# Will this change to a Trainium2 kernel pass its check?

The kernel runs 3 model parts in a row (opt, t5dec, granited) on the 8 cores of one Trainium2 chip. It is written with Tile and Bass and kept as a source tree under src/, which a build step joins into one file. The check builds it, runs it in the instruction-level simulator with the race detector on, and compares the outputs with a reference. The source before the change passes.

## The change

~~~diff
--- a/src/common/exchange.py
+++ b/src/common/exchange.py
@@ -1,5 +1,5 @@
 from src.common.mesh import GROUP
-TINY, SLICE, PARTS = 4.5, 6.5, 8.0
+TINY, SLICE, PARTS = 6.0, 8.0, 11.0
 class Exchange:
     def __init__(self, tc):
         self.tc, self.turn = tc, {}
--- a/src/common/stream.py
+++ b/src/common/stream.py
@@ -3,7 +3,7 @@
 from src.common.mesh import BF16, P
 RATE = 2300.0
 RING = 12
-FIRST = 3.0
+FIRST = 5.0
 @dataclass
 class Load:
     name: str
--- a/src/common/vectors.py
+++ b/src/common/vectors.py
@@ -1,20 +1,27 @@
 from src.common.mesh import BF16, F32, HALF, OWN, P
+from src.common.tasks import after
 class Vectors:
     def __init__(self, cx, sources):
         nc, arena = cx.nc, cx.arena
         n = sum(ap.shape[0] for _, ap in sources)
-        rows = arena.take("vecrows", [n, OWN], BF16)
+        assert n <= P, n
+        self.cx, self.n = cx, n
+        self.rows = rows = arena.take("vecrows", [n, OWN], BF16)
         self.at, at = {}, 0
         for name, ap in sources:
             self.at[name] = at
             nc.scalar.dma_start(out=rows[at : at + ap.shape[0], :], in_=ap)
             at += ap.shape[0]
         self.table = arena.take("vectors", [P, HALF, n], F32)
-        turned = arena.bank("turn", [P, HALF, 64], BF16)
+    def turn(self):
+        cx, n = self.cx, self.n
+        yield after(6.0)
+        turned = cx.arena.bank("turn", [P, HALF, P], BF16)
         for j in range(HALF):
-            nc.tensor.transpose(turned[:, j, 0:n], rows[:, j * P : (j + 1) * P], cx.consts.ident[0:n, 0:n])
-        nc.vector.tensor_copy(self.table, turned[:, :, 0:n])
-        arena.give(rows)
+            cx.nc.tensor.transpose(turned[:, j, 0:n], self.rows[:, j * P : (j + 1) * P], cx.consts.ident[0:n, 0:n])
+        cx.nc.vector.tensor_copy(self.table, turned[:, :, 0:n])
+        cx.arena.give(self.rows)
+        cx.tasks.mark("vectors")
     def pair(self, name, row=0):
         return self.table[:, :, self.at[name] + row]
     def col(self, name, j, row=0):
--- a/src/opt/config.py
+++ b/src/opt/config.py
@@ -6,9 +6,8 @@
 UP_TILES = UP // P
 EPS = 1e-5
 SHARDS = {
-    "opt_x": (None, SPLIT),
     "opt_w_down": (None, SPLIT, None),
-    **{f"opt_{n}": (None, SPLIT) for n in ("g_a", "b_a", "b_q", "b_k", "b_v", "b_o", "g_m", "b_m", "b_up", "b_down")},
+    **{f"opt_{n}": (None, SPLIT) for n in ("b_q", "b_k", "b_v", "b_o", "g_m", "b_m", "b_up", "b_down")},
     **{f"opt_w_{n}": (None, None, SPLIT) for n in ("q", "k", "v", "o", "up")},
 }
 
--- a/src/opt/entry.py
+++ b/src/opt/entry.py
@@ -1,17 +1,60 @@
-from src.common.mesh import BF16, F32, HALF, OWN, P
-from src.opt.config import CHUNKS
-def load_rows(cx):
-    rows = []
-    for c in range(CHUNKS):
-        rows.append(cx.arena.take("xrows", [P, OWN], BF16))
-        cx.nc.sync.dma_start(out=rows[c], in_=cx.ins["opt_x"][c * P : (c + 1) * P, :])
-    return rows
-def turn_rows(cx, rows):
-    turned = cx.arena.bank("turn", [P, HALF, P], BF16)
-    for j in range(HALF):
-        cx.nc.tensor.transpose(turned[:, j, :], rows[:, j * P : (j + 1) * P], cx.consts.ident)
-    x = cx.arena.take("x", [P, HALF, P], F32)
-    cx.nc.vector.tensor_copy(x, turned)
-    cx.arena.give(rows)
-    return x
+from concourse import bass
+from src.common.layernorm import inverse_root
+from src.common.mesh import ACT, ALU, BF16, D, F32, HALF, KT, OWN, P
+from src.common.tasks import after, need, work
+from src.opt.config import CHUNKS, EPS
+STATS = 512
+class Prompt:
+    def __init__(self, cx):
+        nc, x = cx.nc, cx.ins["opt_x"]
+        self.cx = cx
+        self.rows = [cx.arena.take("xrows", [P, D], BF16) for _ in range(CHUNKS)]
+        self.own = cx.arena.take("xown", [P, CHUNKS, OWN], BF16)
+        for c in range(CHUNKS):
+            queue = nc.scalar if c else nc.sync
+            queue.dma_start(out=self.rows[c], in_=x[c * P : (c + 1) * P, :])
+        mine = x[:, bass.ds(nc.sync.partition_id() * OWN, OWN)]
+        nc.sync.dma_start(out=self.own, in_=mine.rearrange("(c p) f -> p c f", p=P))
+        self.left = CHUNKS
+    def slice(self, c):
+        cx = self.cx
+        turned = cx.arena.bank("turn", [P, HALF, P], BF16)
+        for j in range(HALF):
+            cx.nc.tensor.transpose(turned[:, j, :], self.own[:, c, j * P : (j + 1) * P], cx.consts.ident)
+        x = cx.arena.take("x", [P, HALF, P], F32)
+        cx.nc.vector.tensor_copy(x, turned)
+        self.left -= 1
+        if not self.left:
+            cx.arena.give(self.own)
+        return x
+    def norm(self, c):
+        cx = self.cx
+        nc, arena = cx.nc, cx.arena
+        rows = self.rows[c]
+        stats, moments, scale = arena.take("stats", [P, D // STATS, 6]), arena.take("moments", [P, 2]), arena.take("scale", [P, 1])
+        for n in range(D // STATS):
+            nc.vector.bn_stats(stats[:, n, :], rows[:, n * STATS : (n + 1) * STATS])
+        nc.vector.bn_aggr(moments, stats.rearrange("p n s -> p (n s)"))
+        inverse_root(cx, scale, moments[:, 1:2], EPS)
+        flat = arena.take("flat", [P, KT, P], BF16)
+        nc.vector.tensor_scalar(flat.rearrange("p k f -> p (k f)"), rows, moments[:, 0:1], scale, ALU.subtract, ALU.mult)
+        arena.give(rows, stats, moments, scale)
+        yield after(4.0)
+        yield need("vectors")
+        h = arena.take("h", [P, KT, P], BF16)
+        for half in range(2):
+            tp = arena.bank("turn", [P, 8, P], BF16)
+            for k in range(8):
+                nc.tensor.transpose(tp[:, k, :], flat[:, 8 * half + k, :], cx.consts.ident)
+            for k in range(8):
+                at = 8 * half + k
+                gain, bias = (cx.vec.col(n, at % HALF, at // HALF) for n in ("opt_g_first", "opt_b_first"))
+                if k % 2:
+                    nc.scalar.activation(h[:, at, :], tp[:, k, :], ACT.Identity, scale=gain, bias=bias)
+                else:
+                    nc.vector.tensor_scalar(h[:, at, :], tp[:, k, :], gain, bias, ALU.mult, ALU.add)
+            yield work(0.6)
+        arena.give(flat)
+        yield after(1.0)
+        return h
 
--- a/src/opt/layer.py
+++ b/src/opt/layer.py
@@ -1,16 +1,15 @@
 from src.common.mesh import BF16, HALF, OWN, P
 from src.common.output import store_rows
 from src.opt.config import CHUNKS, LAYERS, TOKENS
-from src.opt.entry import turn_rows
 from src.opt.ffn import feed_forward
 from src.opt.selfattn import self_attention
 def stores(cx):
     return [(cx.arena.take("keys", [P, HALF, TOKENS], BF16), cx.arena.take("vals", [P, CHUNKS, OWN], BF16)) for _ in range(LAYERS)]
-def chunk(cx, c, rows, layers):
+def chunk(cx, c, prompt, layers):
     lane = f"chunk{c}"
-    x = turn_rows(cx, rows)
+    x = prompt.slice(c)
     for i in range(LAYERS):
-        yield from self_attention(cx, i, c, x, layers[i], lane)
+        yield from self_attention(cx, i, c, x, layers[i], lane, prompt)
         yield from feed_forward(cx, i, x, lane)
     y = cx.arena.take("y", x.shape, BF16)
     cx.nc.vector.tensor_copy(y, x)
--- a/src/opt/plan.py
+++ b/src/opt/plan.py
@@ -1,12 +1,17 @@
+from concourse import bass
 from src.common.mesh import OWN
 from src.common.plans import column_blocks
-from src.opt.config import CHUNKS
+from src.opt.config import CHUNKS, LAYERS
 def loads(ins, i):
     out = []
     for n in ("q", "k", "v", "o", "up", "down"):
         out += column_blocks(f"opt{i}{n}", ins[f"opt_w_{n}"][i], CHUNKS)
     return out
-def vectors(ins):
-    out = [(f"opt_{n}", ins[f"opt_{n}"][:, :]) for n in ("g_a", "b_a", "b_q", "b_k", "b_v", "b_o", "g_m", "b_m", "b_down")]
+def vectors(cx):
+    ins = cx.ins
+    own = bass.ds(cx.nc.scalar.partition_id() * OWN, OWN)
+    out = [(f"opt_{n}_first", ins[f"opt_{n}_a"][0:1, :].rearrange("i (r f) -> (i r) f", f=OWN)) for n in "gb"]
+    out += [(f"opt_{n}_a", ins[f"opt_{n}_a"][1:LAYERS, own]) for n in "gb"]
+    out += [(f"opt_{n}", ins[f"opt_{n}"][:, :]) for n in ("b_q", "b_k", "b_v", "b_o", "g_m", "b_m", "b_down")]
     return out + [("opt_b_up", ins["opt_b_up"][:, :].rearrange("i (r f) -> (i r) f", f=OWN))]
 
--- a/src/opt/selfattn.py
+++ b/src/opt/selfattn.py
@@ -25,10 +25,15 @@
     cx.tasks.mark(f"opt{i}keys{c}")
     yield work(32 * MM)
     return q
-def self_attention(cx, i, c, x, store, lane):
+def self_attention(cx, i, c, x, store, lane, prompt):
     nc, arena, vec = cx.nc, cx.arena, cx.vec
-    recv = yield from layer_norm(cx, x, lambda j: vec.col("opt_g_a", j, i), lambda j: vec.col("opt_b_a", j, i), EPS, lane)
-    q = yield from project_heads(cx, i, c, gathered(recv, P), store)
+    if i == 0:
+        recv = yield from prompt.norm(c)
+        h = lambda k: recv[:, k, :]
+    else:
+        recv = yield from layer_norm(cx, x, lambda j: vec.col("opt_g_a", j, i - 1), lambda j: vec.col("opt_b_a", j, i - 1), EPS, lane)
+        h = gathered(recv, P)
+    q = yield from project_heads(cx, i, c, h, store)
     arena.give(recv)
     yield need(*(f"opt{i}keys{b}" for b in range(c + 1)))
     keys, vals = store
--- a/src/schedule.py
+++ b/src/schedule.py
@@ -10,10 +10,10 @@
 from src.granited import plan as granited_plan
 from src.granited.cache import Caches
 from src.granited.config import LAYERS as GRANITED_LAYERS
-from src.opt import entry as opt_entry
 from src.opt import layer as opt_layer
 from src.opt import plan as opt_plan
 from src.opt.config import CHUNKS
+from src.opt.entry import Prompt
 from src.t5dec import layer as t5dec_layer
 from src.t5dec import plan as t5dec_plan
 from src.t5dec.memory import Memory
@@ -23,8 +23,8 @@
     for i in range(GRANITED_LAYERS):
         loads += granited_plan.loads(ins, i)
     return loads
-def first_chunk(cx, rows, stores, memory, caches):
-    y0 = yield from opt_layer.chunk(cx, 0, rows, stores)
+def first_chunk(cx, prompt, stores, memory, caches):
+    y0 = yield from opt_layer.chunk(cx, 0, prompt, stores)
     y1 = yield from t5dec_layer.layer(cx, y0, memory, "chunk0")
     yield from granited_layer.layers(cx, y1, caches, "chunk0")
 def run(tc, ins, outs, stack):
@@ -32,15 +32,16 @@
     cx.arena = Arena(tc, stack)
     cx.exchange = Exchange(tc)
     with tc.manual_schedule(engines={ENGINE.PE}):
-        rows = opt_entry.load_rows(cx)
+        prompt = Prompt(cx)
         cx.consts = Consts(cx.nc, cx.arena)
-        cx.vec = Vectors(cx, [*opt_plan.vectors(ins), *t5dec_plan.vectors(ins), *granited_plan.vectors(ins)])
+        cx.vec = Vectors(cx, [*opt_plan.vectors(cx), *t5dec_plan.vectors(ins), *granited_plan.vectors(ins)])
         cx.stream = Stream(tc, cx.arena, all_loads(ins))
         cx.tasks = Chooser(cx.stream)
+        cx.tasks.add("vectors", cx.vec.turn(), -1)
         stores, memory, caches = opt_layer.stores(cx), Memory(cx), Caches()
-        cx.tasks.add("chunk0", first_chunk(cx, rows[0], stores, memory, caches), 0)
+        cx.tasks.add("chunk0", first_chunk(cx, prompt, stores, memory, caches), 0)
         for c in range(1, CHUNKS):
-            cx.tasks.add(f"chunk{c}", opt_layer.chunk(cx, c, rows[c], stores), c)
+            cx.tasks.add(f"chunk{c}", opt_layer.chunk(cx, c, prompt, stores), c)
         cx.tasks.add("memory", memory.steps(cx), 5)
         cx.tasks.add("caches", caches.steps(cx), 10)
         cx.tasks.run()
~~~

## Review

The diff moves the transpose of the vector table into a task named "vectors", which ends with cx.tasks.mark and is awaited through need("vectors"). Which lines of src/ define after, need, mark and add, and which use need and the table readers vec.col and vec.pair?

~~~text
$ grep -rnE 'def (after|need|work|mark|add|run)\b|vec\.(col|pair|row|table|at)|need\(|Vectors' src
src/schedule.py:8:from src.common.vectors import Vectors
src/schedule.py:30:def run(tc, ins, outs, stack):
src/schedule.py:37:        cx.vec = Vectors(cx, [*opt_plan.vectors(ins), *t5dec_plan.vectors(ins), *granited_plan.vectors(ins)])
src/common/down.py:7:        yield need(f"{name}{d}", f"{name}{d + 1}")
src/common/vectors.py:2:class Vectors:
src/common/gated_ffn.py:20:            yield need(load)
src/common/tasks.py:7:def work(us):
src/common/tasks.py:9:def after(us):
src/common/tasks.py:11:def need(*names):
src/common/tasks.py:24:    def add(self, name, steps, rank):
src/common/tasks.py:26:    def mark(self, event):
src/common/tasks.py:39:    def run(self):
src/t5dec/layer.py:12:    yield from gated_ffn(cx, x, lambda j: cx.vec.col("t5dec_g_m", j), "t5", HID_TILES, EPS, gelu_tanh, 1.0, lane)
src/t5dec/attn.py:10:    yield need(name)
src/t5dec/attn.py:25:    yield need(name)
src/t5dec/attn.py:34:    recv = yield from gather_scaled(cx, x, lambda j: cx.vec.col("t5dec_g_a", j), lane)
src/t5dec/attn.py:40:    yield need("t5v0")
src/t5dec/attn.py:52:    recv = yield from gather_scaled(cx, x, lambda j: cx.vec.col("t5dec_g_c", j), lane)
src/t5dec/attn.py:56:    yield need("memory")
src/t5dec/memory.py:15:        yield need("t5ck0", "t5cv0", f"t5mem{b}")
src/opt/selfattn.py:14:        yield need(f"opt{i}{name}0")
src/opt/selfattn.py:18:        nc.vector.tensor_tensor(out, acc, over(vec.pair(f"opt_b_{name}", i), P), ALU.add)
src/opt/selfattn.py:20:    yield need(f"opt{i}v0")
src/opt/selfattn.py:30:    recv = yield from layer_norm(cx, x, lambda j: vec.col("opt_g_a", j, i), lambda j: vec.col("opt_b_a", j, i), EPS, lane)
src/opt/selfattn.py:33:    yield need(*(f"opt{i}keys{b}" for b in range(c + 1)))
src/opt/selfattn.py:37:    nc.vector.tensor_tensor(send, mix, over(vec.pair("opt_b_v", i), P), ALU.add)
src/opt/selfattn.py:43:    yield need(f"opt{i}o0")
src/opt/selfattn.py:48:    add_rows(cx, x, acc, lambda j: vec.col("opt_b_o", j, i))
src/opt/ffn.py:12:        yield need(name)
src/opt/ffn.py:17:            bias = cx.vec.col("opt_b_up", j, i * UP_TILES // HALF + u)
src/opt/ffn.py:26:    recv = yield from layer_norm(cx, x, lambda j: vec.col("opt_g_m", j, i), lambda j: vec.col("opt_b_m", j, i), EPS, lane)
src/opt/ffn.py:31:    add_rows(cx, x, acc, lambda j: vec.col("opt_b_down", j, i))
src/granited/layer.py:15:        yield need(f"gr{i}keys")
src/granited/layer.py:18:        yield from gated_ffn(cx, x, lambda j: cx.vec.col("granited_g_m", j, i), f"gr{i}", HID_TILES, EPS, silu, SHARE, lane)
src/granited/attn.py:26:        recv = yield from gather_scaled(cx, x, lambda j: cx.vec.col("granited_g_a", j, layer), lane)
src/granited/attn.py:29:        yield need(name + "q0", name + "k0")
src/granited/attn.py:38:        yield need(name + "v0")
src/granited/attn.py:114:        yield need(f"gr{layer}vc")
src/granited/attn.py:135:        yield need(name)
src/granited/cache.py:9:            yield need(f"gr{i}kc")
(43 lines in all)
~~~

The grep put after, need, mark, add and run in src/common/tasks.py lines 7 to 39, and showed table readers in src/opt, src/t5dec and src/granited, with src/opt/selfattn.py line 18 reading opt_b_ columns after the layer norm. How does run choose among ready tasks, what clock does after use, does rank -1 matter, and what happens when no task is ready?

~~~text
$ cat -n src/common/tasks.py | sed -n '1,75p'
1	from dataclasses import dataclass, field
2	@dataclass
3	class Step:
4	    cost: float = 0.0
5	    delay: float = 0.0
6	    need: tuple = ()
7	def work(us):
8	    return Step(cost=us)
9	def after(us):
10	    return Step(delay=us)
11	def need(*names):
12	    return Step(need=names)
13	@dataclass
14	class Task:
15	    name: str
16	    steps: object
17	    rank: int
18	    ready: float = 0.0
19	    need: tuple = field(default_factory=tuple)
20	class Chooser:
21	    def __init__(self, stream):
22	        self.stream, self.tasks, self.events, self.clock = stream, [], set(), 0.0
23	        self.log = []
24	    def add(self, name, steps, rank):
25	        self.tasks.append(Task(name, steps, rank, self.clock))
26	    def mark(self, event):
27	        self.events.add(event)
28	    def when(self, task):
29	        at = task.ready
30	        for name in task.need:
31	            if name in self.stream.names:
32	                there = self.stream.expected(name)
33	                if there is None:
34	                    return None
35	                at = max(at, there)
36	            elif name not in self.events:
37	                return None
38	        return at
39	    def run(self):
40	        self.stream.fill(self.clock)
41	        while self.tasks:
42	            times = [(t, self.when(t)) for t in self.tasks]
43	            times = [(t, at) for t, at in times if at is not None]
44	            assert times, f"no task can go on: {[(t.name, t.need) for t in self.tasks]}"
45	            ready = [t for t, at in times if at <= self.clock]
46	            if not ready:
47	                self.clock = min(at for _, at in times)
48	                continue
49	            task = min(ready, key=lambda t: t.rank)
50	            task.need = ()
51	            try:
52	                step = next(task.steps)
53	            except StopIteration:
54	                self.tasks.remove(task)
55	                self.log.append((self.clock, task.name, "end"))
56	                continue
57	            self.clock += step.cost
58	            task.ready, task.need = self.clock + step.delay, step.need
59	            self.stream.fill(self.clock)
~~~

Chooser.run answers: line 49 picks the lowest rank among ready tasks, the clock is a build-time estimate, and line 44 asserts if nothing can go on, so need("vectors") orders table readers at build time. The diff drops the layer_norm before the attention of layer 0, whose exchange may have also ordered later exchanges. How does src/common/exchange.py choose its streams and wait for arrivals?

~~~text
$ cat -n src/common/exchange.py | sed -n '1,80p'
1	from src.common.mesh import GROUP
2	TINY, SLICE, PARTS = 4.5, 6.5, 8.0
3	class Exchange:
4	    def __init__(self, tc):
5	        self.tc, self.turn = tc, {}
6	    def send(self, out, mine, lane, **pattern):
7	        tc = self.tc
8	        turn = self.turn[lane] = 1 - self.turn.get(lane, 1)
9	        with tc.collective(replica_groups=GROUP, shared_outs=[out], sems=1, stream=f"{lane}{turn}") as cc:
10	            (recv,) = cc.sems
11	            inc = cc.remote_dma_broadcast_einops(out, mine, remote_sem=recv, **pattern)
12	            cc.wait_inc(recv, inc, acquire=[out])
13	    def gather(self, out, mine, lane, pattern="R p f -> S p R f"):
14	        self.send(out, mine, lane, repeat=pattern)
15	    def scatter(self, out, parts, lane, pattern="R p S f -> S p R f"):
16	        self.send(out, parts, lane, rearrange=pattern)
~~~

Exchange.send takes two streams per lane in alternation (line 8 and 9) and calls wait_inc with acquire=[out]; line 9 also names the receiving tile in shared_outs, and what that guards is not shown in those lines. Which lines of src/common do the exchanges and take "turn", "scale" and other arena tiles, and which give them back?

~~~text
$ grep -rnE 'exchange\.(gather|scatter|send)|arena\.(bank|take|give|share|shared)|(^| )(bank|take|give)\(' src/common
src/common/gates.py:8:    tmp = cx.arena.take("gatetmp", g.shape)
src/common/gates.py:12:    cx.arena.give(tmp)
src/common/gates.py:15:    tmp, square = cx.arena.take("gatetmp", g.shape), cx.arena.take("gatetmp", g.shape)
src/common/gates.py:23:    cx.arena.give(tmp, square)
src/common/down.py:5:    part = cx.arena.take("part", [P, 16, t], BF16)
src/common/down.py:8:        acc = cx.arena.bank("acc", [P, 4, t])
src/common/down.py:17:    cx.arena.give(hid)
src/common/output.py:7:    turned = arena.bank("turn", [t, HALF, P], BF16)
src/common/output.py:10:    mine = arena.take("mine", [t, OWN], BF16)
src/common/output.py:12:    rows = arena.take("outrows", [t, CORES, OWN], BF16)
src/common/output.py:13:    cx.exchange.gather(rows, mine, lane)
src/common/output.py:14:    arena.give(mine)
src/common/output.py:17:    arena.give(rows)
src/common/arena.py:15:    def take(self, size, oldest):
src/common/arena.py:25:    def give(self, start, size):
src/common/arena.py:45:    def take(self, name, shape, dtype=F32, zone="work"):
src/common/arena.py:55:    def give(self, *tiles):
src/common/arena.py:59:    def bank(self, kind, shape, dtype=F32):
src/common/rmsnorm.py:8:    send = arena.take("send", [P, (HALF + 1) * t], BF16)
src/common/rmsnorm.py:9:    square = arena.take("square", [P, HALF, t])
src/common/rmsnorm.py:14:    recv = arena.take("recv", [P, CORES, (HALF + 1) * t], BF16)
src/common/rmsnorm.py:15:    cx.exchange.gather(recv, send, lane)
src/common/rmsnorm.py:16:    arena.give(send, square)
src/common/rmsnorm.py:21:    mean = cx.arena.bank("stat", [P, t])
src/common/rmsnorm.py:24:    row = cx.arena.take("scale", [P, t])
src/common/rmsnorm.py:29:    mean = cx.arena.bank("stat", [t, 1])
src/common/rmsnorm.py:32:    col = cx.arena.take("column", [t, 1])
src/common/stream.py:30:            load.tile = self.arena.take("w_" + load.name, [P, *load.shape], BF16, "weights")
src/common/stream.py:50:            self.arena.give(load.tile)
src/common/consts.py:5:        take = arena.take
src/common/consts.py:6:        scratch = take("scratch", [P, P], F32)
src/common/consts.py:8:        self.ident32 = take("ident32", [P, P], F32)
src/common/consts.py:10:        self.ident = take("ident", [P, P], BF16)
src/common/consts.py:12:        self.causal = take("causal", [P, P], BF16)
src/common/consts.py:13:        tri = take("scratch", [P, P], F32)
src/common/consts.py:17:        self.ones_col = take("ones_col", [P, 1], F32)
src/common/consts.py:19:        self.ones16 = take("ones16", [P, 1], BF16)
src/common/consts.py:21:        self.mean = take("mean", [P, P], BF16)
src/common/consts.py:25:            self.eps[value] = take("eps", [P, 1], F32)
src/common/consts.py:27:        arena.give(scratch, tri)
(78 lines in all)
~~~

The diff uses class Arena through arena.take and arena.bank. Where is Arena defined, and which further lines in src/ mention opt_g_a, opt_b_a, opt_x, the function layer_norm, inverse_root or partition_id that the diff changes or newly calls?

~~~text
$ grep -rnE 'class Arena|opt_g_a|opt_b_a|opt_x|def layer_norm|def inverse_root|partition_id|SHARDS|class Consts' src
src/main.py:7:    return {**opt_config.SHARDS, **t5dec_config.SHARDS, **granited_config.SHARDS}
src/common/arena.py:36:class Arena:
src/common/consts.py:3:class Consts:
src/common/layernorm.py:4:def inverse_root(cx, out, variance, eps):
src/common/layernorm.py:28:def layer_norm(cx, x, gain, bias, eps, lane):
src/t5dec/config.py:8:SHARDS = {
src/opt/selfattn.py:30:    recv = yield from layer_norm(cx, x, lambda j: vec.col("opt_g_a", j, i), lambda j: vec.col("opt_b_a", j, i), EPS, lane)
src/opt/config.py:8:SHARDS = {
src/opt/config.py:9:    "opt_x": (None, SPLIT),
src/opt/entry.py:7:        cx.nc.sync.dma_start(out=rows[c], in_=cx.ins["opt_x"][c * P : (c + 1) * P, :])
src/granited/config.py:10:SHARDS = {
~~~

The two greps put class Arena at src/common/arena.py line 36, take at 45, give at 55 and bank at 59, and inverse_root and layer_norm in src/common/layernorm.py; no partition_id appears in src/ before the change. Where does the arena place work tiles, in which order does it reuse freed ranges, and how does bank treat a "turn" tile of a different shape?

~~~text
$ cat -n src/common/arena.py | sed -n '1,75p'
1	from src.common.mesh import F32, P, mybir
2	KB = 1024
3	ZONES = {"weights": 120 * KB, "work": 86 * KB}
4	BANKS = {"acc": (0, 1), "score": (2, 3, 4), "turn": (5,), "mix": (6,), "stat": (7,)}
5	BANK = 2 * KB
6	GRAIN = 32
7	def nbytes(shape, dtype):
8	    n = mybir.dt.size(dtype)
9	    for s in shape[1:]:
10	        n *= s
11	    return n
12	class Zone:
13	    def __init__(self, start, size):
14	        self.free, self.clock, self.low = [(start, start + size, 0)], 0, size
15	    def take(self, size, oldest):
16	        fits = [r for r in self.free if r[1] - r[0] >= size]
17	        if not fits:
18	            return None
19	        run = min(fits, key=lambda r: (r[2], r[0]) if oldest else r[0])
20	        self.free.remove(run)
21	        if run[1] - run[0] > size:
22	            self.free.append((run[0] + size, run[1], run[2]))
23	        self.low = min(self.low, sum(b - a for a, b, _ in self.free))
24	        return run[0]
25	    def give(self, start, size):
26	        self.clock += 1
27	        self.free.append((start, start + size, self.clock))
28	        self.free.sort()
29	        merged = [self.free[0]]
30	        for a, b, t in self.free[1:]:
31	            if merged[-1][1] == a:
32	                merged[-1] = (merged[-1][0], b, max(t, merged[-1][2]))
33	            else:
34	                merged.append((a, b, t))
35	        self.free = merged
36	class Arena:
37	    def __init__(self, tc, stack):
38	        self.sbuf = stack.enter_context(tc.sbuf_pool(name="arena", bufs=1))
39	        self.psum = stack.enter_context(tc.psum_pool(name="banks", bufs=1))
40	        self.zones, at = {}, 0
41	        for name, size in ZONES.items():
42	            self.zones[name] = Zone(at, size)
43	            at += size
44	        self.held, self.turn, self.count = {}, {}, 0
45	    def take(self, name, shape, dtype=F32, zone="work"):
46	        size = -(-nbytes(shape, dtype) // GRAIN) * GRAIN
47	        at = self.zones[zone].take(size, zone == "work")
48	        if at is None:
49	            assert zone == "weights", f"no room for {name}: {self.zones[zone].free}"
50	            return None
51	        self.count += 1
52	        tile = self.sbuf.tile(list(shape), dtype, name=f"{name}_{self.count}", offset=at)
53	        self.held[tile.tensor.name] = (zone, at, size)
54	        return tile
55	    def give(self, *tiles):
56	        for tile in tiles:
57	            zone, at, size = self.held.pop(tile.tensor.name)
58	            self.zones[zone].give(at, size)
59	    def bank(self, kind, shape, dtype=F32):
60	        n = self.turn[kind] = self.turn.get(kind, -1) + 1
61	        banks = BANKS[kind]
62	        assert nbytes(shape, dtype) <= BANK, (kind, shape)
63	        return self.psum.tile(list(shape), dtype, name=f"{kind}{n}", offset=banks[n % len(banks)] * BANK)
64	    def two_banks(self, kind):
65	        n = self.turn[kind] = len(BANKS[kind]) * (self.turn.get(kind, 0) // len(BANKS[kind]) + 1) + 1
66	        return self.psum.tile([P, 2, 512], F32, name=f"{kind}pair{n}", offset=BANKS[kind][0] * BANK)
~~~

The grep put layer_norm at src/common/layernorm.py line 28. Which exchanges does the dropped layer_norm of layer 0 make, and how many turns of the lane does it take?

~~~text
$ cat -n src/common/layernorm.py | sed -n '1,60p'
1	from src.common.exchange import SLICE, TINY
2	from src.common.mesh import ACT, ALU, BF16, CORES, HALF, P, middle
3	from src.common.tasks import after, work
4	def inverse_root(cx, out, variance, eps):
5	    cx.nc.scalar.activation(out, variance, ACT.Ln, bias=cx.consts.eps[eps][0 : out.shape[0], :])
6	    cx.nc.scalar.activation(out, out, ACT.Exp, scale=-0.5)
7	def split(cx, high, low, value):
8	    cx.nc.vector.tensor_copy(high, value)
9	    cx.nc.vector.tensor_tensor(low, value, high, ALU.subtract)
10	def own_sums(cx, x, lane):
11	    nc, arena, consts = cx.nc, cx.arena, cx.consts
12	    t = x.shape[2]
13	    both = arena.take("both", [P, 2, HALF, t])
14	    high, low = (arena.take("split", [P, 2, HALF, t], BF16) for _ in range(2))
15	    nc.vector.tensor_copy(both[:, 0], x)
16	    nc.scalar.activation(both[:, 1], x, ACT.Square)
17	    split(cx, high, low, both)
18	    sums = arena.bank("stat", [1, 2, t])
19	    terms = [part[:, :, j, :] for part in (high, low) for j in range(HALF)]
20	    for n, term in enumerate(terms):
21	        nc.tensor.matmul(sums, lhsT=consts.ones16, rhs=term, start=n == 0, stop=n == len(terms) - 1)
22	    row = arena.take("row", [1, 2, 2 * t], BF16)
23	    split(cx, row[:, 0], row[:, 1], sums.rearrange("o q t -> o (q t)"))
24	    rows = arena.take("rows", [CORES, 2, 2 * t], BF16)
25	    cx.exchange.gather(rows.rearrange("r h f -> r (h f)"), row.rearrange("o h f -> o (h f)"), lane, "R p f -> S (R p) f")
26	    arena.give(both, high, low, row)
27	    return rows
28	def layer_norm(cx, x, gain, bias, eps, lane):
29	    nc, arena, consts = cx.nc, cx.arena, cx.consts
30	    t = x.shape[2]
31	    rows = own_sums(cx, x, lane)
32	    yield work(0.6)
33	    yield after(TINY + 2.0)
34	    means = arena.bank("stat", [P, 2 * t])
35	    for h in range(2):
36	        nc.tensor.matmul(means, lhsT=consts.mean[0:CORES, :], rhs=rows[:, h, :], start=h == 0, stop=h == 1)
37	    mean, scale = arena.take("mean", [P, t]), arena.take("scale", [P, t])
38	    c = arena.take("centered", [P, HALF, t])
39	    nc.vector.tensor_copy(mean, means[:, 0:t])
40	    nc.vector.tensor_tensor(scale, mean, mean, ALU.mult)
41	    nc.vector.tensor_tensor(scale, means[:, t:], scale, ALU.subtract)
42	    nc.vector.tensor_scalar(scale, scale, 0.0, None, ALU.max)
43	    inverse_root(cx, scale, scale, eps)
44	    nc.vector.tensor_tensor(c, x, middle(mean, HALF), ALU.subtract)
45	    nc.vector.tensor_tensor(c, c, middle(scale, HALF), ALU.mult)
46	    send = arena.take("send", [P, HALF * t], BF16)
47	    for j in range(HALF):
48	        nc.vector.tensor_scalar(send[:, j * t : (j + 1) * t], c[:, j, :], gain(j), bias(j), ALU.mult, ALU.add)
49	    recv = arena.take("recv", [P, CORES, HALF * t], BF16)
50	    cx.exchange.gather(recv, send, lane)
51	    arena.give(rows, mean, scale, c, send)
52	    yield work(0.3)
53	    yield after(SLICE + 3.0)
54	    return recv
~~~

Arena answers: bank always uses bank 5 for "turn", limit 2048 bytes, and take, in the work zone, picks the fitting range that was freed longest ago; layer_norm makes two sends (lines 25 and 50), so each lane keeps its parity. Hazards: remote writes onto xrows, xown or flat ranges on a slower core; partition_id registers; work-zone room. Which lines in the library mention shared_outs, a handshake or partition_id?

~~~text
$ grep -rnE 'shared_outs|def partition_id|def collective|def manual_schedule|handshake|peers? (is|are|has|have)|ready_sem' lib/concourse
(library or docs, not printed)
~~~

The library grep showed that handshakes exist, as in lib/concourse/kernels/custom_comms/quad_alltoall.py lines 905 and 915 where shared_outs is used, but not what a collective guards; partition_id itself was not shown. What do the pages say of shared_outs, the handshake, partition_id and manual_schedule?

~~~text
$ grep -rnE 'shared_outs|partition_id|manual_schedule|stream=|handshake.*(order|slot|wait)' docs
(library or docs, not printed)
~~~

The pages put a remote DMA into a peer behind a handshake whose group holds that peer, tc.collective's entry barrier being one such, and name shared_outs for tiles that other cores write; manual_schedule fixes the issue order of the engines it lists, within its region, while Tile adds data waits; partition_id was not shown. Three lines of the first grep were cut off in src/granited, after cache.py. Do the caches or other granited code read the vector table?

~~~text
$ grep -rnE '\bvec\b|take\(|^[A-Z_, ]+ = |vectors|def steps' src/granited
src/granited/config.py:2:LAYERS = 3
src/granited/config.py:3:SEQS = 32
src/granited/config.py:4:PAST = 256
src/granited/config.py:5:GROUPS = 4
src/granited/config.py:6:HIDDEN = 4096 // CORES
src/granited/config.py:7:HID_TILES = HIDDEN // P
src/granited/config.py:8:EPS = 1e-5
src/granited/config.py:9:SHARE = 0.5
src/granited/config.py:10:SHARDS = {
src/granited/layer.py:10:    x = cx.arena.take("x", [first.shape[0], first.shape[1], SEQS], F32)
src/granited/layer.py:18:        yield from gated_ffn(cx, x, lambda j: cx.vec.col("granited_g_m", j, i), f"gr{i}", HID_TILES, EPS, silu, SHARE, lane)
src/granited/layer.py:19:    y = cx.arena.take("y", x.shape, BF16)
src/granited/attn.py:12:        spread = arena.take("slots", [P, SEQS * (P + GROUPS)], BF16)
src/granited/attn.py:16:        self.member = arena.take("member", [P, SEQS], BF16)
src/granited/attn.py:17:        one = arena.take("one", [P, SEQS])
src/granited/attn.py:26:        recv = yield from gather_scaled(cx, x, lambda j: cx.vec.col("granited_g_a", j, layer), lane)
src/granited/attn.py:34:        qk = arena.take("qk", [P, HALF + 1, SEQS], BF16)
src/granited/attn.py:41:        vals = arena.take("newvals", [SEQS, HEAD], BF16)
src/granited/attn.py:59:        new = arena.take("newkeys", [P, SEQS], BF16)
src/granited/attn.py:62:        self.terms = arena.take("terms", [P, SEQS, GROUPS])
src/granited/attn.py:81:        peak, total = arena.take("peak", [P, 1]), arena.take("total", [P, 2])
src/granited/attn.py:84:        prob = arena.take("prob", [P, PAST + 1])
src/granited/attn.py:91:        norm = arena.take("norm", [P, PAST + 1], BF16)
src/granited/attn.py:106:        turned = arena.take("turned", [P, 2, P], BF16)
src/granited/attn.py:108:        diag, lone = arena.take("diag", [P, P], BF16), arena.take("lone", [SEQS, P], BF16)
src/granited/attn.py:127:        send = cx.arena.take("send", [P, HALF, SEQS], BF16)
src/granited/attn.py:130:        got = cx.arena.take("recv", [P, CORES, HALF * SEQS], BF16)
src/granited/plan.py:16:def vectors(ins):
src/granited/cache.py:7:    def steps(self, cx):
src/granited/cache.py:11:            self.keys[i] = cx.arena.take("cachekeys", [P, SEQS, P], BF16)
src/granited/rotate.py:5:    swapped, turn = arena.take("swapped", [P, P], F32), arena.take("turn", [P, P], F32)
src/granited/rotate.py:9:    nc.vector.tensor_scalar(turn, ident, cx.vec.col("cos", 0), None, ALU.mult)
src/granited/rotate.py:10:    out = arena.take("rotation", [P, P], BF16)
src/granited/rotate.py:11:    nc.vector.scalar_tensor_tensor(out, swapped, cx.vec.col("sin", 0), turn, ALU.mult, ALU.add)
~~~

The pages name shared_outs and the entry barrier for remote writes, while room in the work zone and the partition_id offsets stay open. Line 3 of src/common/arena.py gives 86 KB to work tiles. Which tiles do src/opt and its neighbours keep in the work zone beside the 4 KB rows, flat and h tiles of the diff, and what are CHUNKS, TOKENS and LAYERS?

~~~text
$ grep -rnE '^(P|D|OWN|KT|HALF|CORES|TOKENS|CHUNKS|LAYERS|UP|MEM|SPAN|KEYS|HID|GROUP|SPLIT)[A-Z_, ]* = |take\("?f?"?(keys|vals|q|k|v|mem|ck|cv|h|hid|prob|soft|send|x|y|parts|recv|rows|mix|e|up)|def vectors|def steps' src
src/common/mesh.py:2:CORES = 8
src/common/mesh.py:3:P = 128
src/common/mesh.py:4:D = 2048
src/common/mesh.py:5:OWN = D // CORES
src/common/mesh.py:6:HALF = OWN // P
src/common/mesh.py:7:KT = D // P
src/common/mesh.py:10:GROUP = [list(range(CORES))]
src/common/mesh.py:11:SPLIT = ("core_a", "core_b", "hbm")
src/common/rmsnorm.py:8:    send = arena.take("send", [P, (HALF + 1) * t], BF16)
src/common/rmsnorm.py:14:    recv = arena.take("recv", [P, CORES, (HALF + 1) * t], BF16)
src/common/consts.py:25:            self.eps[value] = take("eps", [P, 1], F32)
src/common/vectors.py:6:        rows = arena.take("vecrows", [n, OWN], BF16)
src/common/vectors.py:12:        self.table = arena.take("vectors", [P, HALF, n], F32)
src/common/gated_ffn.py:29:    hid = arena.take("hid", [P, tiles, t], BF16)
src/common/attention.py:18:    prob = arena.take("prob", [P, heads, cols])
src/common/layernorm.py:24:    rows = arena.take("rows", [CORES, 2, 2 * t], BF16)
src/common/layernorm.py:46:    send = arena.take("send", [P, HALF * t], BF16)
src/common/layernorm.py:49:    recv = arena.take("recv", [P, CORES, HALF * t], BF16)
src/t5dec/config.py:2:TOKENS = 128
src/t5dec/config.py:3:MEMORY = 1024
src/t5dec/config.py:5:HIDDEN = 5120 // CORES
src/t5dec/config.py:6:HID_TILES = HIDDEN // P
src/t5dec/layer.py:8:    x = cx.arena.take("x", first.shape, F32)
src/t5dec/layer.py:13:    y = cx.arena.take("y", x.shape, BF16)
src/t5dec/attn.py:14:    out = cx.arena.take("heads", [P, HALF, TOKENS], BF16)
src/t5dec/attn.py:19:    send = cx.arena.take("send", [P, HALF, TOKENS], BF16)
src/t5dec/attn.py:21:    got = cx.arena.take("recv", [P, CORES, HALF * TOKENS], BF16)
src/t5dec/attn.py:44:    vals = arena.take("vals", [P, OWN], BF16)
src/t5dec/plan.py:11:def vectors(ins):
src/t5dec/memory.py:7:        self.keys = cx.arena.take("memkeys", [P, HALF, MEMORY], BF16)
src/t5dec/memory.py:8:        self.vals = cx.arena.take("memvals", [P, BLOCKS, OWN], BF16)
src/t5dec/memory.py:9:    def steps(self, cx):
src/t5dec/memory.py:17:        turned = arena.take("memturned", [P, KT, P], BF16)
src/opt/selfattn.py:12:    q = arena.take("q", [P, HALF, P], BF16)
src/opt/selfattn.py:36:    send = arena.take("send", [P, HALF, P], BF16)
src/opt/selfattn.py:38:    got = arena.take("recv", [P, CORES, HALF * P], BF16)
src/opt/config.py:2:LAYERS = 2
src/opt/config.py:3:TOKENS = 384
src/opt/config.py:4:CHUNKS = TOKENS // P
src/opt/config.py:5:UP = 8192 // CORES
(61 lines in all)
~~~

The pages did not show how partition_id works, and the diff uses it on nc.sync and nc.scalar, beside the new calls bn_stats and bn_aggr. Where in the library are partition_id, bn_stats and bn_aggr defined?

~~~text
$ grep -rnE 'def (bn_stats|bn_aggr|partition_id|_partition_id|ds|DynSlice)\b|\.partition_id\(\)|bn_aggr.*(must|assert|expect)|bn_stats.*(must|assert|expect)|bn_stats\(|bn_aggr\(' lib/concourse
(library or docs, not printed)
~~~

rotate.py lines 9 and 11 also read the table (cos, sin); partition_id, bn_stats and bn_aggr exist in the library stubs; CHUNKS is 384/128 = 3 and LAYERS is 2. The caller of rotate.py, the stream and the core-dependent DMA offsets under Tile were not read and stay open. Does the changed kernel pass the check?

## Verdict

1. The change loads whole prompt rows on each core, computes the first layer norm of layer 0 locally, and moves the vector transpose into a task.
2. Unfilled table: construction order guarded it before. Now chunks wait at need("vectors") in norm; tasks.py lines 36-37 hold them until mark. The vectors task waits 6.0 on the build clock, and lines 46-48 advance to it, so line 44 does not assert there. rotate.py lines 9 and 11 read cos and sin; their caller was not read. In run, as the diff shows it, nothing outside a task calls it, so likely chunk0 does, after layer 0. This stays open, with low weight.
3. Exchange streams: layer_norm sends twice (layernorm.py lines 25 and 50), and exchange.py line 8 alternates two turns, so dropping it keeps the parity. Exchange.send lists its out tile in shared_outs, and the docs name the entry barrier of tc.collective; its code was not read.
4. Banks: every bank of kind "turn" is bank 5 (arena.py line 4). 8*128*2 = 2048 bytes equals the limit of line 62. The diff has no yield between a bank's fill and its readers.
5. Room: three xrows, flat and h tiles are 3*3*4096 = 36864 bytes of 88064; memkeys and memvals likely add 8192. Fragmentation is open, likely harmless.
6. Values: row at//HALF, half at%HALF matches the (r f) split. Offsets by partition_id weigh most; likely core order equals shard order, as gathers assume. Likely passes.

Forecast: passes.

## The check

~~~text
tile_stack_opt_t5dec_granited.py: 37 modules, 1252 lines
Relative error of output 0 in the simulator: 4.894e-03
Relative error of output 1 in the simulator: 6.381e-03
Relative error of output 2 in the simulator: 7.308e-03
1 passed
~~~

## What the pass rests on

The changed kernel passed with errors of 4.894e-03, 6.381e-03 and 7.308e-03. Safety rests most on need("vectors") in norm, since norm comes back 4.0 after its statistics and the table task 6.0. The earlier grep put the memory task in src/t5dec/memory.py, with steps at line 9. What does it wait for before it can advance the build clock?

~~~text
$ cat -n src/t5dec/memory.py | sed -n '1,35p'
1	from src.common.matmul import MM, project, project_rows
2	from src.common.mesh import BF16, HALF, KT, OWN, P
3	from src.common.tasks import need, work
4	from src.t5dec.config import BLOCKS, MEMORY
5	class Memory:
6	    def __init__(self, cx):
7	        self.keys = cx.arena.take("memkeys", [P, HALF, MEMORY], BF16)
8	        self.vals = cx.arena.take("memvals", [P, BLOCKS, OWN], BF16)
9	    def steps(self, cx):
10	        for b in range(BLOCKS):
11	            yield from self.block(cx, b)
12	        cx.tasks.mark("memory")
13	    def block(self, cx, b):
14	        nc, arena = cx.nc, cx.arena
15	        yield need("t5ck0", "t5cv0", f"t5mem{b}")
16	        rows = cx.stream.get(f"t5mem{b}")
17	        turned = arena.take("memturned", [P, KT, P], BF16)
18	        for half in range(2):
19	            tp = arena.bank("turn", [P, 8, P], BF16)
20	            for k in range(8):
21	                nc.tensor.transpose(tp[:, k, :], rows[:, half * 8 + k, :], cx.consts.ident)
22	            nc.scalar.copy(turned[:, half * 8 : half * 8 + 8, :], tp)
23	            yield work(8 * 0.07)
24	        cx.stream.done(f"t5mem{b}")
25	        acc = arena.bank("acc", [P, HALF, P])
26	        project(cx, acc, cx.stream.get("t5ck0"), 0, HALF, lambda k: turned[:, k, :], KT)
27	        cx.stream.done("t5ck0")
28	        nc.vector.tensor_copy(self.keys[:, :, b * P : (b + 1) * P], acc)
29	        yield work(32 * MM)
30	        acc = arena.bank("acc", [P, OWN])
31	        project_rows(cx, acc, cx.stream.get("t5cv0"), lambda k: turned[:, k, :], KT)
32	        cx.stream.done("t5cv0")
33	        nc.scalar.copy(self.vals[:, b, :], acc)
34	        arena.give(turned)
35	        yield work(32 * MM)
~~~

Beside the memory task, src/granited/rotate.py reads cos and sin from the table, and its caller stayed open. Which lines in src/ import or call what rotate.py defines, so that it is known whether another reader of the table can come before the task named "vectors"?

~~~text
$ grep -rnE 'rotate|[Rr]otation|"vectors"' src
src/schedule.py:40:        cx.tasks.add("vectors", cx.vec.turn(), -1)
src/common/vectors.py:15:        self.table = arena.take("vectors", [P, HALF, n], F32)
src/common/vectors.py:24:        cx.tasks.mark("vectors")
src/opt/entry.py:43:        yield need("vectors")
src/granited/layer.py:8:from src.granited.rotate import rotation
src/granited/layer.py:12:    att = Attention(cx, rotation(cx))
src/granited/attn.py:9:    def __init__(self, cx, rotation):
src/granited/attn.py:10:        self.cx, self.rotation = cx, rotation
src/granited/attn.py:46:        nc.tensor.matmul(turned[:, 0:HALF, :], lhsT=self.rotation, rhs=qk[:, 0:HALF, :], start=True, stop=True)
src/granited/attn.py:47:        nc.tensor.matmul(turned[0:HEAD, HALF, :], lhsT=self.rotation[0:HEAD, 0:HEAD], rhs=qk[0:HEAD, HALF, :], start=True, stop=True)
src/granited/rotate.py:2:def rotation(cx):
src/granited/rotate.py:10:    out = arena.take("rotation", [P, P], BF16)
~~~

The new src/opt/entry.py holds norm with after(4.0) and need("vectors") on separate lines, as the diff printed. What is the exact text and place of these lines, and does any yield with a cost stand before them in norm?

~~~text
$ cat -n src/opt/entry.py | sed -n '30,62p'
30	    def norm(self, c):
31	        cx = self.cx
32	        nc, arena = cx.nc, cx.arena
33	        rows = self.rows[c]
34	        stats, moments, scale = arena.take("stats", [P, D // STATS, 6]), arena.take("moments", [P, 2]), arena.take("scale", [P, 1])
35	        for n in range(D // STATS):
36	            nc.vector.bn_stats(stats[:, n, :], rows[:, n * STATS : (n + 1) * STATS])
37	        nc.vector.bn_aggr(moments, stats.rearrange("p n s -> p (n s)"))
38	        inverse_root(cx, scale, moments[:, 1:2], EPS)
39	        flat = arena.take("flat", [P, KT, P], BF16)
40	        nc.vector.tensor_scalar(flat.rearrange("p k f -> p (k f)"), rows, moments[:, 0:1], scale, ALU.subtract, ALU.mult)
41	        arena.give(rows, stats, moments, scale)
42	        yield after(4.0)
43	        yield need("vectors")
44	        h = arena.take("h", [P, KT, P], BF16)
45	        for half in range(2):
46	            tp = arena.bank("turn", [P, 8, P], BF16)
47	            for k in range(8):
48	                nc.tensor.transpose(tp[:, k, :], flat[:, 8 * half + k, :], cx.consts.ident)
49	            for k in range(8):
50	                at = 8 * half + k
51	                gain, bias = (cx.vec.col(n, at % HALF, at // HALF) for n in ("opt_g_first", "opt_b_first"))
52	                if k % 2:
53	                    nc.scalar.activation(h[:, at, :], tp[:, k, :], ACT.Identity, scale=gain, bias=bias)
54	                else:
55	                    nc.vector.tensor_scalar(h[:, at, :], tp[:, k, :], gain, bias, ALU.mult, ALU.add)
56	            yield work(0.6)
57	        arena.give(flat)
58	        yield after(1.0)
59	        return h
~~~

memory.py line 15 waits for t5 loads and line 23 costs time after that; whether those loads are due before 4.0 was not shown, though likely not. The grep put rotation in granited/layer.py line 12, which the diff reaches after the opt layers of chunk0. entry.py has the wait at line 43 and no costed yield before it. What does the check report without it?

Line 43 of src/opt/entry.py keeps norm from writing the readers of opt_g_first and opt_b_first (lines 51 to 55) ahead of the task that fills the vector table. Without it chunk0 resumes at 4.0 on the build clock and writes both halves by 4.0 + 0.6 + 0.6 = 5.2, before the table task is due at 6.0. The reads then precede the copy into the table in program order, so Tile has no earlier write to make them wait for, and the table's SBUF bytes are likely read unwritten.

~~~diff
--- a/src/opt/entry.py
+++ b/src/opt/entry.py
@@ -40,7 +40,6 @@
         nc.vector.tensor_scalar(flat.rearrange("p k f -> p (k f)"), rows, moments[:, 0:1], scale, ALU.subtract, ALU.mult)
         arena.give(rows, stats, moments, scale)
         yield after(4.0)
-        yield need("vectors")
         h = arena.take("h", [P, KT, P], BF16)
         for half in range(2):
             tp = arena.bank("turn", [P, 8, P], BF16)
~~~

The check should fail with a bad read: the simulator, or likely the build before it, should report an uninitialized read of the tile named vectors by the gain and bias operations at lines 53 or 55 of src/opt/entry.py.

~~~text
tile_stack_opt_t5dec_granited.py: 37 modules, 1251 lines
E   concourse.bass_interp.WorkerFailure: Worker process crashed during simulation: 1 (exit code 1), 2 (exit code 1), 3 (exit code 1), 4 (exit code 1), 5 (exit code 1), 6 (exit code 1), 7 (exit code 1), 8 (exit code 1)
E   Worker 1 raised RuntimeError: Attempt to read data for sbuf tensor vectors_16_158 (id: 21) accessed memory that's uninitialized [len(self.mem_ids) = 498]
E   caused by RuntimeError: in instruction I-326: OpDebugInfo(OpDebugInfoData { op_name: None, tensorizer_id: None, filename: Some("tile_stack_opt_t5dec_granited.py"), lineno: Some(457), bass_funcname: Some("opt_entry__Prompt.norm"), kernel_name: Some("test_tile_stack_opt_t5dec_granited:timed_kernel"), 
E   (The other workers' errors are in this exception's `raised`, and on stderr.)
1 failed
~~~

## Why

The change fills the tile vectors in a task of its own, and line 43 of src/opt/entry.py, need("vectors"), holds norm until turn in src/common/vectors.py marks that event after the copy. Chooser.when in src/common/tasks.py returns None for an unmarked event, so norm's reads of gain and bias are written after the copy. With that line alone removed from the changed kernel, the run failed: worker 1 raised an uninitialized read of vectors_16_158 in Prompt.norm. The runs do not isolate the other parts of the change, such as the dropped exchanges, the partition_id offsets or the room in the work zone. In these kernels, the versions that wrote the table's fill ahead of its readers, in the constructor or with norm held at need("vectors"), passed, and the version without that wait failed.

Read before the verdict: src/common/tasks.py:1-75, src/common/exchange.py:1-80, src/common/arena.py:1-75, src/common/layernorm.py:1-60.
